# Will this change to a Trainium2 kernel pass its check?

The kernel runs 3 model parts in a row (ditl, santa, persimmon) on the 8 cores of one Trainium2 chip. It is written with Tile and Bass and kept as a source tree under src/, which a build step joins into one file. The check builds it, runs it in the instruction-level simulator with the race detector on, and compares the outputs with a reference. The source before the change passes.

## The change

~~~diff
--- a/src/ditl/attention.py
+++ b/src/ditl/attention.py
@@ -5,26 +5,29 @@
 def unit(env, m, g, h):
     nc, c, index = env.nc, env.consts, 2 * g + h
     lo, free = 64 * h, 64 - 64 * h
-    queries = slice(g * 512, (g + 1) * 512)
+    queries = m.q[:, h, g].rearrange("p r i -> p (r i)")
+    keys = m.k[:, h].rearrange("p r t -> p (r t)")
     def score(i):
         def f(pair):
-            q = m.q[lo : lo + 64, h, (4 * g + i) * 128 : (4 * g + i + 1) * 128]
+            q = queries[lo : lo + 64, i * 128 : (i + 1) * 128]
             for b in range(2):
-                last = nc.tensor.matmul(pair[:, b, :], q, m.k[lo : lo + 64, h, b * 512 : (b + 1) * 512], start=True, stop=True)
+                last = nc.tensor.matmul(pair[:, b, :], q, keys[lo : lo + 64, b * 512 : (b + 1) * 512], start=True, stop=True)
             return last, pair.rearrange("p b f -> p (b f)"), m.mw[:, index, free + i : free + i + 1]
         return f
     def key(j):
         def f(bank):
-            last = nc.tensor.matmul(bank, m.k[:, h, j * 128 : (j + 1) * 128], m.q[:, h, queries], start=True, stop=True)
+            last = nc.tensor.matmul(bank, keys[:, j * 128 : (j + 1) * 128], queries, start=True, stop=True)
             return last, bank, m.pt[:, index % 2, j, :]
         return f
     def turn(t):
         return nc.tensor.transpose(t, m.mw[:, index, :], c.ident[:])
     def shift(t):
-        out = m.q[free : free + 64, h, queries].rearrange("p (b f) -> p b f", b=4)
+        out = queries[free : free + 64].rearrange("p (b f) -> p b f", b=4)
         src = t[free : free + 64].unsqueeze(1).broadcast_to([64, 4, 128])
         return nc.vector.tensor_tensor(out=out, in0=src, in1=c.blocks[free : free + 64], op=MUL)
     def weigh(j, bank):
+        if index + j == 0:
+            env.stream.go(nc.tensor)
         for i in range(4):
             last = nc.tensor.matmul(bank[:, 65 * i : 65 * i + 65], m.pt[:, index % 2, j, i * 128 : (i + 1) * 128], m.v[:, j, h, :],
                                     start=j == 0 and i == 0, stop=j == 7, skip_group_check=True)
--- a/src/ditl/layer.py
+++ b/src/ditl/layer.py
@@ -5,13 +5,13 @@
 from src.santa import weights as santa_weights
 def start(env):
     nc, m = env.nc, env.ditl
+    weights.mod(env)
+    mod.load(env, m)
     for i, (p, n, rows) in enumerate(tokens.own_rows(env.ins["ditl_x"], env.pid)):
         (nc.sync, nc.scalar)[i % 2].dma_start(out=m.x[p : p + n, :], in_=rows)
-    mod.load(env, m)
-    weights.mod(env)
-    weights.qkv(env)
+    weights.q(env, (0,))
     pack = columns.Pack(m.rows)
-    for name in ("b_q", "b_k", "b_v", "b_up"):
+    for name in ("b_q", "b_k", "b_up"):
         pack.load(nc.scalar, name, env.ins["ditl_" + name])
     qkv.load(env, m)
     out.load(env, m)
@@ -19,29 +19,42 @@
 def run(env):
     nc, tc = env.nc, env.tc
     m = env.ditl = env.arena.table("a", plan.TABLE)
-    with tc.collective(replica_groups=ALL, shared_outs=[m.hs0[:], m.hs1[:], m.modrow[:], m.mixes[:]], sems=4) as cc:
+    landing = [m.modrow[:], m.q[0:64, 0], m.q[64:128, 1], m.k[0:64, 0], m.k[64:128, 1], m.v[:, :, :, 0:64], m.mixes[:]]
+    with tc.collective(replica_groups=ALL, shared_outs=landing, sems=5) as cc:
         pack = start(env)
         c = consts.build(env)
-        ln.first(env, m)
-        exchange.gather(cc, 0, m.hs0[:], m.xt0[:], "R p k i -> S p R k i")
-        exchange.gather(cc, 1, m.hs1[:], m.xt1[:], "R p k i -> S p R k i")
         mod.compute(env, m)
-        exchange.gather(cc, 2, m.modrow[:], m.own_rows[:].unsqueeze(1), "R i o f -> S o R i f")
+        exchange.gather(cc, 0, m.modrow[:], m.own_rows[:].unsqueeze(1), "R i o f -> S o R i f")
+        turned = ln.first(env, m)
+        pack.turn(nc, env.arena.bank(7), c.ident)
+        pack.out(nc, m.bias[:], "b_q", "b_k")
+        pack.out(nc, m.bup[:], "b_up", "b_up")
         qkv.prepare(env, m)
-        pack.turn(nc, env.arena.bank(7), c.ident)
-        pack.out(nc, m.bias[:], "b_q", "b_v")
-        pack.out(nc, m.bup[:], "b_up", "b_up")
+        env.stream.hold()
+        weights.q(env, (1,))
+        weights.k(env)
+        weights.v(env)
+        mod.spread(env, m)
+        ln.scale_first(env, m, turned)
+        for i, (name, own, dst) in enumerate((("q", m.qo, m.q), ("k", m.ko, m.k))):
+            qkv.turned(env, m, name, own, 8 * i, i)
+            for h in range(2):
+                rows, last = slice(64 * h, 64 * h + 64), h == 1
+                if i == 0:
+                    exchange.scatter(cc, 1, dst[rows, h], own[rows].rearrange("p s (g i) -> p s g i", g=2), "R p S g i -> S p g R i", wait=last, acquire=dst[:])
+                else:
+                    exchange.scatter(cc, 2, dst[rows, h], own[rows], "R p S t -> S p R t", wait=last, acquire=dst[:])
+        qkv.values(env, m)
+        exchange.scatter(cc, 3, m.v[:, :, :, 0:64], m.vo[:].rearrange("p s (h f) -> p s h f", h=2), "R p S h f -> S p R h f", acquire=m.v[:])
         env.stream.hold()
         weights.out(env)
-        weights.up(env, range(0, 7))
-        mod.spread(env, m)
-        qkv.run(env, m)
-        weights.up(env, range(7, 8))
+        weights.up(env, range(0, 5))
         out.base(env, m, m.x, 0, m.bo)
         attention.run(env, m)
         for g, mix in enumerate((m.mix0, m.mix1)):
-            exchange.scatter(cc, 3, m.mixes[:, :, g, :], mix[:], "R p (S i) -> S p R i", wait=g == 1, acquire=m.mixes[:])
+            exchange.scatter(cc, 4, m.mixes[:, :, g, :], mix[:], "R p (S i) -> S p R i", wait=g == 1, acquire=m.mixes[:])
     env.stream.hold()
+    weights.up(env, range(5, 8))
     weights.down(env, range(0, 2))
     out.run(env, m)
     weights.down(env, range(2, 4))
--- a/src/ditl/ln.py
+++ b/src/ditl/ln.py
@@ -2,46 +2,39 @@
 from src.common.section import section
 from src.common.types import ACT, ADD, BF16, MUL
 from src.ditl import config as cfg
+def turned(env, m, s, x):
+    nc, c = env.nc, env.consts
+    n = norm.normalise(nc, s, m.xn[:], x[:], m.work, 2, cfg.EPS, c.minus_half)
+    nc.tensor.wait_ge(s.dve.sem, n)
+    banks = [env.arena.bank(2 + k // 4).bitcast(BF16)[:, (k % 4) * 128 : (k % 4 + 1) * 128] for k in range(8)]
+    return banks, list(norm.turn(nc, s, banks, [m.xn[:, k * 128 : (k + 1) * 128] for k in range(8)], c.ident[:]))
+def modulated(env, m, s, out, banks, first):
+    nc = env.nc
+    for k in range(8):
+        scale, shift = (m.cols[:, i + k : i + k + 1] for i in (first, first + 8))
+        if k < 4:
+            s.dve.up(nc.vector.tensor_scalar(out=out[:, k, :], in0=banks[k], scalar1=scale, scalar2=shift, op0=MUL, op1=ADD))
+        else:
+            s.act.up(nc.scalar.activation(out[:, k, :], banks[k], ACT.Identity, bias=shift, scale=scale))
 def first(env, m):
     nc, c = env.nc, env.consts
     with section(env, "a_ln1") as s:
         for i in range(2):
             norm.stats(nc, s, m.x[:, i * 512 : (i + 1) * 512], m.work, i)
-        n = norm.normalise(nc, s, m.xn[:], m.x[:], m.work, 2, cfg.EPS, c.minus_half)
-        nc.tensor.wait_ge(s.dve.sem, n)
-        banks = [env.arena.bank(k // 4).bitcast(BF16)[:, (k % 4) * 128 : (k % 4 + 1) * 128] for k in range(8)]
-        a, b = norm.turn(nc, s, banks, [m.xn[:, k:1024:8] for k in range(8)], c.ident[:])
-        for eng, up, n, lo, copy in ((nc.vector, s.dve, a, 0, nc.vector.tensor_copy), (nc.scalar, s.act, b, 4, nc.scalar.copy)):
-            src = env.arena.bank(lo // 4).bitcast(BF16)[:, 0:512].rearrange("p (k g i) -> p k g i", k=4, g=2)
-            eng.wait_ge(s.pe.sem, n)
-            for g, xt in enumerate((m.xt0, m.xt1)):
-                up.up(copy(xt[:, lo : lo + 4, :], src[:, :, g, :]))
-                s.free(up, xt)
-        s.free(s.dve, m.x, m.xn, m.work, c.minus_half, *env.arena.banks(0, 1))
-        s.free(s.act, *env.arena.banks(0, 1))
-        s.free(s.pe, c.ident, m.xn)
+        banks, _ = turned(env, m, s, m.x)
+        s.free(s.dve, m.x, m.xn, m.work, c.minus_half)
+        s.free(s.pe, c.ident, m.xn, *env.arena.banks(2))
         s.free(s.pool, m.work, c.minus_half)
-def modulate(env, m, s, g):
-    nc, hs = env.nc, (m.hs0, m.hs1)[g]
-    for k in range(8):
-        out = m.ht[:, k, g * 512 : (g + 1) * 512].rearrange("p (r i) -> p r i", r=8)
-        scale, shift = (m.cols[:, c + k : c + k + 1] for c in (cfg.C_SCALE1, cfg.C_SHIFT1))
-        if k < 6:
-            yield s.dve, s.dve.up(nc.vector.tensor_scalar(out=out, in0=hs[:, :, k, :], scalar1=scale, scalar2=shift, op0=MUL, op1=ADD))
-        else:
-            yield s.act, s.act.up(nc.scalar.activation(out, hs[:, :, k, :], ACT.Identity, bias=shift, scale=scale))
+    return banks
+def scale_first(env, m, banks):
+    with section(env, "a_ln1b") as s:
+        modulated(env, m, s, m.h, banks, cfg.C_SCALE1)
+        s.free(s.dve, m.h, m.cols, *env.arena.banks(2))
+        s.free(s.act, m.h, m.cols, *env.arena.banks(2))
 def second(env, m, s):
-    nc, c = env.nc, env.consts
-    n = norm.normalise(nc, s, m.xn[:], m.x1[:], m.work, 2, cfg.EPS, c.minus_half)
-    nc.tensor.wait_ge(s.dve.sem, n)
-    banks = [env.arena.bank(2 + k // 4).bitcast(BF16)[:, (k % 4) * 128 : (k % 4 + 1) * 128] for k in range(8)]
-    a, b = norm.turn(nc, s, banks, [m.xn[:, k * 128 : (k + 1) * 128] for k in range(8)], c.ident[:])
+    nc = env.nc
+    banks, (a, b) = turned(env, m, s, m.x1)
     nc.vector.wait_ge(s.pe.sem, a)
     nc.scalar.wait_ge(s.pe.sem, b)
-    for k in range(8):
-        scale, shift = (m.cols[:, i + k : i + k + 1] for i in (cfg.C_SCALE2, cfg.C_SHIFT2))
-        if k < 4:
-            s.dve.up(nc.vector.tensor_scalar(out=m.h2[:, k, :], in0=banks[k], scalar1=scale, scalar2=shift, op0=MUL, op1=ADD))
-        else:
-            s.act.up(nc.scalar.activation(m.h2[:, k, :], banks[k], ACT.Identity, bias=shift, scale=scale))
+    modulated(env, m, s, m.h2, banks, cfg.C_SCALE2)
 
--- a/src/ditl/mod.py
+++ b/src/ditl/mod.py
@@ -7,7 +7,7 @@
     nc.scalar.dma_start(out=m.bm[:], in_=ins["ditl_b_mod"][:].rearrange("(t f) -> t f", t=6))
 def compute(env, m):
     nc, c = env.nc, env.consts
-    ps, t = env.arena.bank(2), env.arena.bank(3)
+    ps, t = env.arena.bank(0), env.arena.bank(1)
     ws = [env.stream.get(f"a_mod{j}") for j in range(2)]
     with section(env, "a_mod", 1) as s:
         n = s.act.up(nc.scalar.activation(m.th[:], m.cond[:], ACT.Tanh, scale=0.5))
@@ -24,18 +24,19 @@
         n = s.pe.up(nc.tensor.transpose(t[0 : cfg.MOD, 0:128], m.own[:], c.ident32[:]))
         nc.vector.wait_ge(s.pe.sem, n)
         s.dve.up(nc.vector.tensor_tensor(out=m.own_rows[:], in0=t[0 : cfg.MOD, 0:128], in1=m.bm[:], op=ADD))
-        s.free(s.pe, *ws, m.sc, m.own, c.ident32, *env.arena.banks(2, 3))
-        s.free(s.dve, m.th, m.sc, m.cond, m.own, m.own_rows, m.bm, *env.arena.banks(2, 3))
+        s.free(s.pe, *ws, m.sc, m.own, c.ident32, *env.arena.banks(0))
+        s.free(s.dve, m.th, m.sc, m.cond, m.own, m.own_rows, m.bm, *env.arena.banks(0))
         s.free(s.act, m.th, m.cond)
 def spread(env, m):
     nc, c = env.nc, env.consts
     row = m.modrow[:].rearrange("o r i f -> o (r i f)")
     cols, a = env.arena.bank(0), env.arena
     with section(env, "a_spread", 1) as s:
-        for at, first, step in ((cfg.C_SCALE1, cfg.SCALE1, 8), (cfg.C_SHIFT1, cfg.SHIFT1, 8), (cfg.C_SCALE2, cfg.SCALE2, 1), (cfg.C_SHIFT2, cfg.SHIFT2, 1)):
+        for at, first in ((cfg.C_SCALE1, cfg.SCALE1), (cfg.C_SHIFT1, cfg.SHIFT1), (cfg.C_SCALE2, cfg.SCALE2), (cfg.C_SHIFT2, cfg.SHIFT2)):
             for k in range(8):
-                part = row[:, first + k : first + 1024 : 8] if step == 8 else row[:, first + 128 * k : first + 128 * k + 128]
+                part = row[:, first + 128 * k : first + 128 * k + 128]
                 last = nc.tensor.matmul(cols[:, at + k : at + k + 1], part, c.ones[0:1, 0:1], start=True, stop=True)
+        env.stream.go(nc.tensor)
         nc.vector.wait_ge(s.pe.sem, s.pe.up(last))
         flat = m.cols[:].rearrange("p (a b k) -> p a b k", a=2, b=2)
         src = cols[:, 0:32].rearrange("p (a b k) -> p a b k", a=2, b=2)
@@ -44,11 +45,11 @@
         s.free(s.dve, m.cols)
         for g, first in enumerate((cfg.GATE1, cfg.GATE2)):
             for half in range(2):
-                bank = a.bank(2 + 2 * g + half)
+                bank = a.bank(4 + 2 * g + half)
                 n = s.pe.up(nc.tensor.matmul(bank, c.ones[0:1, :], row[:, first + half * 512 : first + half * 512 + 512], start=True, stop=True))
                 nc.scalar.wait_ge(s.pe.sem, n)
                 s.act.up(nc.scalar.copy(m.gate[:, g, half * 512 : (half + 1) * 512], bank))
-        s.free(s.pe, m.modrow, c.ones, *a.banks(0, 2, 4, 5))
+        s.free(s.pe, m.modrow, c.ones, *a.banks(0, 4, 5, 6, 7))
         s.free(s.dve, *a.banks(0, 1))
-        s.free(s.act, m.gate, *a.banks(2, 4, 5))
+        s.free(s.act, m.gate, *a.banks(4, 5, 6, 7))
 
--- a/src/ditl/plan.py
+++ b/src/ditl/plan.py
@@ -12,16 +12,19 @@
     "th": ([128, 8], F32, A + 9 * KB + 64),
     "sc": ([128, 8], BF16, A + 9 * KB + 96),
     "cols": ([128, 32], F32, A + 9 * KB + 128),
-    "bias": ([128, 3], F32, A + 9 * KB + 256),
-    "bup": ([128, 32], F32, A + 9 * KB + 288),
-    "rows": ([35, 128], BF16, A + 9 * KB + 416),
-    "xt0": ([128, 8, 64], BF16, A + 10 * KB),
-    "xt1": ([128, 8, 64], BF16, A + 11 * KB),
-    "hs0": ([128, 8, 8, 64], BF16, A + 12 * KB),
-    "hs1": ([128, 8, 8, 64], BF16, A + 20 * KB),
-    "ht": ([128, 8, 1024], BF16, A + 28 * KB),
-    "q": ([128, 2, 1024], BF16, A + 44 * KB),
-    "k": ([128, 2, 1024], BF16, A + 48 * KB),
+    "bias": ([128, 16], F32, A + 9 * KB + 256),
+    "bup": ([128, 32], F32, A + 9 * KB + 320),
+    "rows": ([48, 128], BF16, A + 9 * KB + 448),
+    "y": ([128, 1024], BF16, A + 10 * KB),
+    "pt": ([128, 2, 8, 512], BF16, A + 12 * KB),
+    "hid": ([128, 32, 128], BF16, A + 28 * KB),
+    "h": ([128, 8, 128], BF16, A + 28 * KB),
+    "qo": ([128, 8, 128], BF16, A + 30 * KB),
+    "ko": ([128, 8, 128], BF16, A + 32 * KB),
+    "vo": ([128, 8, 128], BF16, A + 34 * KB),
+    "bv": ([128, 1024], BF16, A + 36 * KB),
+    "q": ([128, 2, 2, 8, 64], BF16, A + 44 * KB),
+    "k": ([128, 2, 8, 128], BF16, A + 48 * KB),
     "v": ([128, 8, 2, 65], BF16, A + 52 * KB),
     "mw": ([128, 4, 128], BF16, A + 54 * KB + 256),
     "mixq": ([128, 8, 128], BF16, A + 55 * KB + 256),
@@ -30,15 +33,11 @@
     "mix1": ([128, 512], BF16, A + 59 * KB),
     "mixes": ([128, 8, 2, 64], BF16, A + 60 * KB),
     "h2": ([128, 8, 128], BF16, A + 62 * KB),
-    "bv": ([128, 128], BF16, A + 57 * KB + 512),
     "bo": ([128, 1024], BF16, A + 64 * KB),
     "bd": ([128, 1024], BF16, A + 66 * KB),
     "gate": ([128, 2, 1024], F32, A + 68 * KB),
-    "modrow": ([1, 8, 6, 128], BF16, A + 84 * KB),
     "xg": ([128, 1024], F32, A + 76 * KB),
     "tmp": ([128, 1024], F32, A + 80 * KB),
-    "y": ([128, 1024], BF16, A + 10 * KB),
-    "pt": ([128, 2, 8, 512], BF16, A + 12 * KB),
-    "hid": ([128, 32, 128], BF16, A + 28 * KB),
+    "modrow": ([1, 8, 6, 128], BF16, A + 84 * KB),
 }
 
--- a/src/ditl/qkv.py
+++ b/src/ditl/qkv.py
@@ -1,45 +1,48 @@
 from src.common.section import section
 from src.common.types import ACT, ADD
 from src.common.weights import broadcast
-from src.ditl import ln
 def load(env, m):
-    env.nc.scalar.dma_start(out=m.bv[:], in_=broadcast(env.ins["ditl_b_v"], 128))
+    env.nc.scalar.dma_start(out=m.bv[:], in_=broadcast(env.ins["ditl_b_v"], 1024))
 def prepare(env, m):
     nc = env.nc
     for h, lo in ((0, 64), (1, 0)):
-        nc.vector.memset(m.q[lo : lo + 64, h, :], 0.0)
-        nc.vector.memset(m.k[lo : lo + 64, h, :], 1.0)
-    nc.gpsimd.memset(m.v[:], 1.0)
-    nc.gpsimd.memset(m.mw[:], 0.0)
-def run(env, m):
-    nc, w, a = env.nc, env.stream.get("a_qkv"), env.arena
-    with section(env, "a_qkv") as s:
-        for g in range(2):
-            cols = slice(g * 512, (g + 1) * 512)
-            scaled = list(ln.modulate(env, m, s, g))
-            if g:
-                env.stream.go(nc.vector)
-            banks = [a.bank(2 + 3 * g + i) for i in range(3)]
-            for i in range(2):
+        nc.vector.memset(m.q[lo : lo + 64, h], 0.0)
+        nc.vector.memset(m.k[lo : lo + 64, h], 1.0)
+    nc.vector.memset(m.v[:, :, :, 64:65], 1.0)
+    nc.vector.memset(m.mw[:], 0.0)
+def turned(env, m, name, out, first, which):
+    nc, a = env.nc, env.arena
+    ws = [env.stream.get(f"a_{name}{j}") for j in range(2)]
+    banks = (0, 1) if name == "q" else (4, 5)
+    with section(env, f"a_{name}", which) as s:
+        for half, b in enumerate(banks):
+            ps = a.bank(b)
+            for i in range(4):
                 for k in range(8):
-                    if i == 0:
-                        nc.tensor.wait_ge(scaled[k][0].sem, scaled[k][1])
-                    last = nc.tensor.matmul(banks[i], w[:, i, k, :], m.ht[:, k, cols], start=k == 0, stop=k == 7)
-                n, dst, bias = s.pe.up(last), (m.q, m.k)[i], m.bias[:, i : i + 1]
+                    w = ws[k // 4][:, k % 4, (4 * half + i) * 128 : (4 * half + i + 1) * 128]
+                    last = nc.tensor.matmul(ps[:, i * 128 : (i + 1) * 128], w, m.h[:, k, :], start=k == 0, stop=k == 7)
+            n, pairs = s.pe.up(last), slice(4 * half, 4 * half + 4)
+            bias = m.bias[:, first + 4 * half : first + 4 * half + 4]
+            if half == 0:
                 nc.vector.wait_ge(s.pe.sem, n)
+                s.dve.up(nc.vector.tensor_tensor(out=out[:, pairs, :], in0=ps.rearrange("p (s t) -> p s t", s=4), in1=bias.unsqueeze(2).broadcast_to([128, 4, 128]), op=ADD))
+            else:
                 nc.scalar.wait_ge(s.pe.sem, n)
-                s.dve.up(nc.vector.tensor_scalar_add(dst[0:64, 0, cols], banks[i][0:64], bias[0:64]))
-                s.act.up(nc.scalar.activation(dst[64:128, 1, cols], banks[i][64:128], ACT.Identity, bias=bias[64:128]))
-            for t in range(4):
-                for k in range(8):
-                    tokens = m.ht[:, k, g * 512 + t * 128 : g * 512 + (t + 1) * 128]
-                    last = nc.tensor.matmul(banks[2][:, t * 128 : (t + 1) * 128], tokens, w[:, 2, k, :], start=k == 0, stop=k == 7)
+                for i in range(4):
+                    s.act.up(nc.scalar.activation(out[:, 4 + i, :], ps[:, i * 128 : (i + 1) * 128], ACT.Identity, bias=bias[:, i : i + 1]))
+        s.free(s.pe, m.h, *ws, *a.banks(*banks))
+        s.free(s.dve, out, m.bias, *a.banks(banks[0]))
+        s.free(s.act, out, m.bias, *a.banks(banks[1]))
+def values(env, m):
+    nc, a = env.nc, env.arena
+    ws = [env.stream.get(f"a_v{j}") for j in range(2)]
+    with section(env, "a_v") as s:
+        for half in range(2):
+            ps, cols = a.bank(6 + half), slice(512 * half, 512 * half + 512)
+            for k in range(8):
+                last = nc.tensor.matmul(ps, m.h[:, k, :], ws[k // 4][:, k % 4, cols], start=k == 0, stop=k == 7)
             nc.vector.wait_ge(s.pe.sem, s.pe.up(last))
-            src, bias = banks[2].rearrange("p (t h f) -> p t h f", t=4, h=2), m.bv[:].rearrange("p (h f) -> p h f", h=2)
-            s.dve.up(nc.vector.tensor_tensor(out=m.v[:, 4 * g : 4 * g + 4, :, 0:64], in0=src, in1=bias.unsqueeze(1).broadcast_to([128, 4, 2, 64]), op=ADD))
-            s.free(s.dve, (m.hs0, m.hs1)[g])
-            s.free(s.act, (m.hs0, m.hs1)[g])
-        s.free(s.pe, w, m.ht)
-        s.free(s.dve, m.q, m.k, m.v, m.ht, m.cols, m.bias, m.bv, *a.banks(2, 4, 5, 6, 7))
-        s.free(s.act, m.q, m.k, m.ht, m.cols, m.bias, *a.banks(2, 4, 5, 6, 7))
+            s.dve.up(nc.vector.tensor_tensor(out=m.vo[:, 4 * half : 4 * half + 4, :].rearrange("p s f -> p (s f)"), in0=ps, in1=m.bv[:, cols], op=ADD))
+        s.free(s.pe, m.h, *ws, *a.banks(6, 7))
+        s.free(s.dve, m.vo, m.bv, *a.banks(6, 7))
 
--- a/src/ditl/weights.py
+++ b/src/ditl/weights.py
@@ -1,18 +1,23 @@
-from src.common.weights import interleaved, tiled
+from src.common.weights import tiled
 def mod(env):
     w = env.ins["ditl_w_mod"].rearrange("(p k) c -> p k c", k=8)
     for j in range(2):
-        env.stream.load(f"a_mod{j}", [128, 4, 768], lambda t, j=j: [(t[:], w[:, 4 * j : 4 * j + 4, :])])
-def qkv(env):
-    names = ["ditl_w_q", "ditl_w_k", "ditl_w_v"]
-    env.stream.load("a_qkv", [128, 3, 8, 128], lambda t: [(t[:, i], interleaved(env.ins[n], 0, 1024, 8)) for i, n in enumerate(names)])
+        env.stream.load(f"a_mod{j}", [128, 4, 768], lambda t, j=j: [(t[:], w[:, 4 * j : 4 * j + 4, :])], slot=j)
+def rows(env, name, slots, js=None):
+    for j in js if js is not None else range(len(slots)):
+        env.stream.load(f"a_{name}{j}", [128, 4, 1024], lambda t, j=j: [(t[:], tiled(env.ins[f"ditl_w_{name}"], 4 * j, 4))], slot=slots[j])
+def q(env, js=None):
+    rows(env, "q", (2, 3), js)
+def k(env):
+    rows(env, "k", (4, 5))
+def v(env):
+    rows(env, "v", (6, 7))
 def out(env):
-    for j in range(2):
-        env.stream.load(f"a_o{j}", [128, 4, 1024], lambda t, j=j: [(t[:], tiled(env.ins["ditl_w_o"], 4 * j, 4))])
+    rows(env, "o", (8, 9))
 def up(env, js):
     for j in js:
-        env.stream.load(f"a_up{j}", [128, 8, 512], lambda t, j=j: [(t[:], tiled(env.ins["ditl_w_up"], 0, 8, (512 * j, 512 * j + 512)))])
+        part = (512 * j, 512 * j + 512)
+        env.stream.load(f"a_up{j}", [128, 8, 512], lambda t, part=part: [(t[:], tiled(env.ins["ditl_w_up"], 0, 8, part))], slot=(10, 11, 0, 1, 2, 3, 4, 5)[j])
 def down(env, js):
-    for j in js:
-        env.stream.load(f"a_down{j}", [128, 4, 1024], lambda t, j=j: [(t[:], tiled(env.ins["ditl_w_down"], 4 * j, 4))])
+    rows(env, "down", (6, 7, 8, 9, 10, 11, 0, 1), js)
 
--- a/src/main.py
+++ b/src/main.py
@@ -11,8 +11,6 @@
 def input_shard_spec():
     return {
         "ditl_w_mod": (None, EIGHT), "ditl_b_mod": (EIGHT,),
-        "ditl_w_q": (None, EIGHT), "ditl_w_k": (None, EIGHT), "ditl_w_v": (None, EIGHT),
-        "ditl_b_q": (EIGHT,), "ditl_b_k": (EIGHT,), "ditl_b_v": (EIGHT,),
         "santa_w_q": (None, EIGHT), "santa_b_q": (EIGHT,),
         "santa_w_up": (None, EIGHT), "santa_b_up": (EIGHT,), "santa_w_down": (EIGHT, None),
         **{f"persimmon_w_{n}": (None, EIGHT) for n in "qkvo"}, **{f"persimmon_b_{n}": (EIGHT,) for n in "qkvo"},
--- a/src/persimmon/weights.py
+++ b/src/persimmon/weights.py
@@ -5,10 +5,10 @@
 def values(env, js):
     w = env.ins["persimmon_v_past"].rearrange("b h s d -> (b h s d)").rearrange("(g p f) -> p g f", p=128, f=512)
     for j in js:
-        env.stream.load(f"c_v{j}", [128, 8, 512], lambda t, j=j: [(t[:], w[:, 8 * j : 8 * j + 8, :])], slot=(10, 3, 4)[j])
+        env.stream.load(f"c_v{j}", [128, 8, 512], lambda t, j=j: [(t[:], w[:, 8 * j : 8 * j + 8, :])], slot=(8, 9, 2)[j])
 def projections(env):
     for i, n in enumerate("qkv"):
-        env.stream.load(f"c_w{n}", [128, 16, 256], lambda t, n=n: [(t[:], env.ins[f"persimmon_w_{n}"].rearrange("(p k) c -> p k c", k=16))], slot=(3, 4, 9)[i])
+        env.stream.load(f"c_w{n}", [128, 16, 256], lambda t, n=n: [(t[:], env.ins[f"persimmon_w_{n}"].rearrange("(p k) c -> p k c", k=16))], slot=(9, 2, 3)[i])
 def out(env):
-    env.stream.load("c_o", [128, 16, 256], lambda t: [(t[:], env.ins["persimmon_w_o"].rearrange("(k p) c -> p k c", p=128))], slot=9)
+    env.stream.load("c_o", [128, 16, 256], lambda t: [(t[:], env.ins["persimmon_w_o"].rearrange("(k p) c -> p k c", p=128))], slot=3)
 
--- a/src/santa/weights.py
+++ b/src/santa/weights.py
@@ -1,15 +1,15 @@
 from src.common.weights import tiled
 def projections(env):
     ins, load, shape = env.ins, env.stream.load, dict(p=128, k=8)
-    load("b_kv", [128, 2, 2, 8, 128], lambda t: [(t[:, i], ins[n].rearrange("(h p k) c -> p h k c", **shape)) for i, n in enumerate(("santa_w_k", "santa_w_v"))], slot=9)
-    load("b_q", [128, 2, 8, 256], lambda t: [(t[:], ins["santa_w_q"].rearrange("(h p k) c -> p h k c", **shape))], slot=10)
+    load("b_kv", [128, 2, 2, 8, 128], lambda t: [(t[:, i], ins[n].rearrange("(h p k) c -> p h k c", **shape)) for i, n in enumerate(("santa_w_k", "santa_w_v"))], slot=2)
+    load("b_q", [128, 2, 8, 256], lambda t: [(t[:], ins["santa_w_q"].rearrange("(h p k) c -> p h k c", **shape))], slot=3)
 def out(env, js):
     for j in js:
-        env.stream.load(f"b_o{j}", [128, 2, 2048], lambda t, j=j: [(t[:], tiled(env.ins["santa_w_o"], 2 * j, 2))], slot=(11, 0, 1, 2, 3, 4, 9, 10)[j])
+        env.stream.load(f"b_o{j}", [128, 2, 2048], lambda t, j=j: [(t[:], tiled(env.ins["santa_w_o"], 2 * j, 2))], slot=(4, 5, 6, 7, 8, 9, 2, 3)[j])
 def up(env):
     for j in range(4):
-        env.stream.load(f"b_up{j}", [128, 4, 1024], lambda t, j=j: [(t[:], tiled(env.ins["santa_w_up"], 4 * j, 4))], slot=5 + j)
+        env.stream.load(f"b_up{j}", [128, 4, 1024], lambda t, j=j: [(t[:], tiled(env.ins["santa_w_up"], 4 * j, 4))], slot=(10, 11, 0, 1)[j])
 def down(env):
     for j in range(4):
-        env.stream.load(f"b_down{j}", [128, 2, 2048], lambda t, j=j: [(t[:], tiled(env.ins["santa_w_down"], 2 * j, 2))], slot=(11, 0, 1, 2)[j])
+        env.stream.load(f"b_down{j}", [128, 2, 2048], lambda t, j=j: [(t[:], tiled(env.ins["santa_w_down"], 2 * j, 2))], slot=(4, 5, 6, 7)[j])
 
~~~

## Review

In run of src/ditl/layer.py the diff keeps one of three exchange.gather calls, that of modrow, and adds q, k and v scatters through exchange.scatter with an acquire argument, those of q and k with wait=last. The question is where these two are defined, and which other lines of src call them or use collective semaphores.

~~~text
$ grep -rnE 'exchange|def gather|def scatter|collective\(|cc\.|acquire' src
src/ditl/layer.py:1:from src.common import columns, consts, exchange, tokens
src/ditl/layer.py:22:    with tc.collective(replica_groups=ALL, shared_outs=[m.hs0[:], m.hs1[:], m.modrow[:], m.mixes[:]], sems=4) as cc:
src/ditl/layer.py:26:        exchange.gather(cc, 0, m.hs0[:], m.xt0[:], "R p k i -> S p R k i")
src/ditl/layer.py:27:        exchange.gather(cc, 1, m.hs1[:], m.xt1[:], "R p k i -> S p R k i")
src/ditl/layer.py:29:        exchange.gather(cc, 2, m.modrow[:], m.own_rows[:].unsqueeze(1), "R i o f -> S o R i f")
src/ditl/layer.py:43:            exchange.scatter(cc, 3, m.mixes[:, :, g, :], mix[:], "R p (S i) -> S p R i", wait=g == 1, acquire=m.mixes[:])
src/ditl/layer.py:57:    with tc.collective(replica_groups=ALL, shared_outs=[env.y0_all[:, :, :]], sems=1) as cc:
src/ditl/layer.py:58:        exchange.gather(cc, 0, env.y0_all[:, :, :], m.y[:], "R p f -> S R p f")
src/common/exchange.py:4:def _land(cc, slot, inc, wait, acquire, sources=()):
src/common/exchange.py:8:        cc.wait_inc(cc.sems[slot], Due.total.pop(key), acquire=[acquire], acquire_for_writing=list(sources))
src/common/exchange.py:9:def gather(cc, slot, dst, src, pattern, wait=True, acquire=None):
src/common/exchange.py:10:    inc = cc.remote_dma_broadcast_einops(dst, src, remote_sem=cc.sems[slot], repeat=pattern)
src/common/exchange.py:11:    _land(cc, slot, inc, wait, dst if acquire is None else acquire)
src/common/exchange.py:12:def scatter(cc, slot, dst, src, pattern, wait=True, acquire=None, **sizes):
src/common/exchange.py:13:    inc = cc.remote_dma_broadcast_einops(dst, src, remote_sem=cc.sems[slot], rearrange=pattern, sizes=sizes or None)
src/common/exchange.py:14:    _land(cc, slot, inc, wait, dst if acquire is None else acquire)
src/common/exchange.py:16:    inc = cc.remote_dma_broadcast_einops(dst, src, remote_sem=cc.sems[slot], reduce=pattern, op=ADD, sizes=sizes or None)
src/santa/layer.py:1:from src.common import exchange, tokens
src/santa/layer.py:9:    with tc.collective(replica_groups=ALL, shared_outs=[m.xs0[:], m.xs1[:], m.kvs[:], m.mixes[:]], sems=4) as cc:
src/santa/layer.py:11:        exchange.gather(cc, 0, m.xs1[:], m.xt[:, 1], "R p k i -> S p R k i")
src/santa/layer.py:12:        exchange.gather(cc, 1, m.xs0[:], m.xt[:, 0], "R p k i -> S p R k i")
src/santa/layer.py:14:        exchange.gather(cc, 2, m.kvs[:], m.kv[:], "R p k t -> S p R k t")
src/santa/layer.py:22:            exchange.scatter(cc, 3, m.mixes[:, :, :, 64 * g : 64 * g + 48], mix[:], "R p h (S i) -> S p R h i", wait=g == 0, acquire=m.mixes[:])
src/santa/layer.py:26:    with tc.collective(replica_groups=ALL, shared_outs=[m.h2s0[:], m.h2s1[:]], sems=2) as cc:
src/santa/layer.py:28:        exchange.gather(cc, 0, m.h2s1[:], m.h2[:, 1], "R p k i -> S p R k i")
src/santa/layer.py:29:        exchange.gather(cc, 1, m.h2s0[:], m.h2[:, 0], "R p k i -> S p R k i")
src/santa/layer.py:36:        with tc.collective(replica_groups=ALL, shared_outs=[z[:] for z in zs], sems=4) as cc:
src/santa/layer.py:41:                exchange.scatter(cc, nb, zs[nb][:], (m.part0, m.part1)[nb % 2][:], "R (S i) t f -> S (R i) t f", i=16)
src/santa/layer.py:47:        with tc.collective(replica_groups=ALL, shared_outs=[dst[:, :, :]], sems=1) as cc:
src/santa/layer.py:48:            exchange.gather(cc, 0, dst[:, :, :], m.y[rows], "R p f -> S R p f")
src/persimmon/layer.py:1:from src.common import exchange
src/persimmon/layer.py:15:    with tc.collective(replica_groups=ALL, shared_outs=[m.hs[:]], sems=1) as cc:
src/persimmon/layer.py:16:        exchange.gather(cc, 0, m.hs[:], m.h[:], "R p k t -> S p R k t")
src/persimmon/layer.py:25:    with tc.collective(replica_groups=ALL, shared_outs=[m.mixes[:], m.ys[:]], sems=2) as cc:
src/persimmon/layer.py:26:        exchange.gather(cc, 0, m.mixes[:], m.mix[:], "R p k t -> S p R k t")
src/persimmon/layer.py:28:        exchange.gather(cc, 1, m.ys[:], m.y[:], "R p f -> S p R f")
~~~

The helpers are gather and scatter in src/common/exchange.py, lines 9 and 12; both end in _land at line 4, which pops a total from Due.total. The question, from that result, is what the key of Due.total is and what happens to the increment when wait is False, since the new q and k scatters wait once for two transfers.

~~~text
$ cat -n src/common/exchange.py | sed -n '1,20p'
1	from src.common.types import ADD
2	class Due:
3	    total = {}
4	def _land(cc, slot, inc, wait, acquire, sources=()):
5	    key = (id(cc), slot)
6	    Due.total[key] = Due.total.get(key, 0) + inc
7	    if wait:
8	        cc.wait_inc(cc.sems[slot], Due.total.pop(key), acquire=[acquire], acquire_for_writing=list(sources))
9	def gather(cc, slot, dst, src, pattern, wait=True, acquire=None):
10	    inc = cc.remote_dma_broadcast_einops(dst, src, remote_sem=cc.sems[slot], repeat=pattern)
11	    _land(cc, slot, inc, wait, dst if acquire is None else acquire)
12	def scatter(cc, slot, dst, src, pattern, wait=True, acquire=None, **sizes):
13	    inc = cc.remote_dma_broadcast_einops(dst, src, remote_sem=cc.sems[slot], rearrange=pattern, sizes=sizes or None)
14	    _land(cc, slot, inc, wait, dst if acquire is None else acquire)
15	def reduce(cc, slot, dst, src, pattern, **sizes):
16	    inc = cc.remote_dma_broadcast_einops(dst, src, remote_sem=cc.sems[slot], reduce=pattern, op=ADD, sizes=sizes or None)
17	    _land(cc, slot, inc, True, dst, [src])
~~~

The key is the collective and slot, and increments without a wait are summed until one wait pops them. The question, from lines 8, 10 and 13 of that file, is where the library defines wait_inc with its acquire argument, remote_dma_broadcast_einops and the collective with its shared_outs and sems arguments.

~~~text
$ grep -rnE 'def (wait_inc|remote_dma_broadcast|remote_dma_broadcast_einops|collective)\b|shared_outs|acquire_for_writing' lib/concourse
(library or docs, not printed)
~~~

The grep pointed to lib/concourse/tile.py, with the collective's contract near line 629, its wait_inc at 727 and the broadcast at 952. The question, from those hits, is what the contract orders before a remote write into a shared output.

~~~text
$ cat -n lib/concourse/tile.py | sed -n '622,700p'
(library or docs, not printed)
~~~

The question is which scatter in src/ditl/layer.py goes without its own wait, and whether its lines show which engine waits.

~~~text
$ cat -n src/ditl/layer.py | sed -n '1,70p'
1	from src.common import columns, consts, exchange, tokens
2	from src.common.types import ALL
3	from src.ditl import attention, ffn, ln, mod, out, plan, qkv, weights
4	from src.santa import layer as santa
5	from src.santa import weights as santa_weights
6	def start(env):
7	    nc, m = env.nc, env.ditl
8	    for i, (p, n, rows) in enumerate(tokens.own_rows(env.ins["ditl_x"], env.pid)):
9	        (nc.sync, nc.scalar)[i % 2].dma_start(out=m.x[p : p + n, :], in_=rows)
10	    mod.load(env, m)
11	    weights.mod(env)
12	    weights.qkv(env)
13	    pack = columns.Pack(m.rows)
14	    for name in ("b_q", "b_k", "b_v", "b_up"):
15	        pack.load(nc.scalar, name, env.ins["ditl_" + name])
16	    qkv.load(env, m)
17	    out.load(env, m)
18	    return pack
19	def run(env):
20	    nc, tc = env.nc, env.tc
21	    m = env.ditl = env.arena.table("a", plan.TABLE)
22	    with tc.collective(replica_groups=ALL, shared_outs=[m.hs0[:], m.hs1[:], m.modrow[:], m.mixes[:]], sems=4) as cc:
23	        pack = start(env)
24	        c = consts.build(env)
25	        ln.first(env, m)
26	        exchange.gather(cc, 0, m.hs0[:], m.xt0[:], "R p k i -> S p R k i")
27	        exchange.gather(cc, 1, m.hs1[:], m.xt1[:], "R p k i -> S p R k i")
28	        mod.compute(env, m)
29	        exchange.gather(cc, 2, m.modrow[:], m.own_rows[:].unsqueeze(1), "R i o f -> S o R i f")
30	        qkv.prepare(env, m)
31	        pack.turn(nc, env.arena.bank(7), c.ident)
32	        pack.out(nc, m.bias[:], "b_q", "b_v")
33	        pack.out(nc, m.bup[:], "b_up", "b_up")
34	        env.stream.hold()
35	        weights.out(env)
36	        weights.up(env, range(0, 7))
37	        mod.spread(env, m)
38	        qkv.run(env, m)
39	        weights.up(env, range(7, 8))
40	        out.base(env, m, m.x, 0, m.bo)
41	        attention.run(env, m)
42	        for g, mix in enumerate((m.mix0, m.mix1)):
43	            exchange.scatter(cc, 3, m.mixes[:, :, g, :], mix[:], "R p (S i) -> S p R i", wait=g == 1, acquire=m.mixes[:])
44	    env.stream.hold()
45	    weights.down(env, range(0, 2))
46	    out.run(env, m)
47	    weights.down(env, range(2, 4))
48	    santa.load(env)
49	    ffn.up(env, m)
50	    weights.down(env, range(4, 6))
51	    santa_weights.projections(env)
52	    weights.down(env, range(6, 8))
53	    ffn.down(env, m)
54	    santa.early(env)
55	def finish(env):
56	    tc, m = env.tc, env.ditl
57	    with tc.collective(replica_groups=ALL, shared_outs=[env.y0_all[:, :, :]], sems=1) as cc:
58	        exchange.gather(cc, 0, env.y0_all[:, :, :], m.y[:], "R p f -> S R p f")
59	    for p, n, rows in tokens.all_rows(env.outs[0]):
60	        env.nc.sync.dma_start(out=rows.rearrange("i r f -> r i f"), in_=env.y0_all[:, p : p + n, :])
~~~

Those lines of src/ditl/layer.py show two holds, at 34 and 44, each followed by weight loads, and do not show the waiting engine; the wait question stays open. Hazards: stream slots reused early, section counts, aliased tiles h, qo, ko, vo and hid, bank reads without a wait. The question, from env.stream.hold, go and s.free in the diff, is where stream, section, arena and norm are defined.

~~~text
$ grep -rnE '^class |def (hold|go|get|load|section|bank|banks|table|free|up|turn|normalise|stats|build)\b' src/common
src/common/norm.py:2:def stats(nc, s, x, work, i):
src/common/norm.py:4:def normalise(nc, s, out, x, work, groups, eps, minus_half, rows=slice(0, 128)):
src/common/norm.py:15:def turn(nc, s, banks, cols, ident):
src/common/section.py:3:class Count:
src/common/section.py:6:    def up(self, inst, by=1):
src/common/section.py:10:class Section:
src/common/section.py:15:    def free(self, count, *tensors, at=None):
src/common/section.py:18:def section(env, name, which=0):
src/common/arena.py:4:class Arena:
src/common/arena.py:18:    def table(self, layer, rows):
src/common/arena.py:23:    def bank(self, i, n=1):
src/common/arena.py:25:    def banks(self, *which):
src/common/arena.py:27:class Table:
src/common/groups.py:1:class Groups:
src/common/stream.py:4:class Stream:
src/common/stream.py:9:    def hold(self):
src/common/stream.py:11:    def go(self, engine):
src/common/stream.py:14:    def load(self, name, shape, srcs, slot=None, eng=None):
src/common/stream.py:28:    def get(self, name):
src/common/consts.py:21:def build(env):
src/common/columns.py:2:class Pack:
src/common/columns.py:5:    def load(self, eng, name, vector):
src/common/columns.py:10:    def turn(self, nc, bank, ident):
src/common/env.py:3:class Env:
src/common/exchange.py:2:class Due:
src/common/attend.py:3:class Unit:
src/common/attend.py:6:class Pipeline:
src/common/attend.py:20:    def turn(self, unit, k):
~~~

The result placed Stream at src/common/stream.py lines 4 to 28, Section in section.py and Arena in arena.py. The question, from the Stream line of that result and the explicit slot arguments in the diff, is how many slots exist and what hold and go order.

~~~text
$ cat -n src/common/stream.py | sed -n '1,40p'
1	from src.common.types import BF16, KB
2	SLOT = 8 * KB
3	SLOTS = 12
4	class Stream:
5	    def __init__(self, env, base):
6	        self.env, self.base, self.next, self.loads = env, base, 0, {}
7	        self.sems = [env.tc.alloc_semaphore(f"slot{i}") for i in range(SLOTS)]
8	        self.gate, self.held, self.opened, self.passed = env.tc.alloc_semaphore("gate"), 0, 0, 0
9	    def hold(self):
10	        self.held += 1
11	    def go(self, engine):
12	        self.opened += 1
13	        engine.nop().then_inc(self.gate, 1)
14	    def load(self, name, shape, srcs, slot=None, eng=None):
15	        slot = self.next % SLOTS if slot is None else slot
16	        self.next = slot + 1
17	        t = self.env.arena.place(f"w_{name}", shape, BF16, self.base + slot * SLOT)
18	        parts, done = srcs(t), {}
19	        with self.env.tc.tile_critical(name=f"load_{name}", done=done):
20	            if self.passed < self.held:
21	                self.passed = self.held
22	                self.env.nc.sync.wait_ge(self.gate, self.held)
23	            for view, src in parts:
24	                (eng or self.env.nc.sync).dma_start(out=view, in_=src).then_inc(self.sems[slot], 16)
25	            done[(self.sems[slot], 16 * len(parts))] = [t[:]]
26	        self.loads[name] = t
27	        return t
28	    def get(self, name):
29	        return self.loads[name]
~~~

There are 12 slots of 8 KB with one semaphore each, loads queue on nc.sync, and a held load waits for the gate to reach the hold count. The question, from lines 9 to 20 there, is where the holds, go calls and loads stand.

~~~text
$ grep -rnE 'stream\.(hold|go|load)\(|weights\.[a-z]+\(env|^ALL|santa\.(load|early)\(|def (load|early|run|finish)\(env' src
src/ditl/layer.py:11:    weights.mod(env)
src/ditl/layer.py:12:    weights.qkv(env)
src/ditl/layer.py:19:def run(env):
src/ditl/layer.py:34:        env.stream.hold()
src/ditl/layer.py:35:        weights.out(env)
src/ditl/layer.py:36:        weights.up(env, range(0, 7))
src/ditl/layer.py:39:        weights.up(env, range(7, 8))
src/ditl/layer.py:44:    env.stream.hold()
src/ditl/layer.py:45:    weights.down(env, range(0, 2))
src/ditl/layer.py:47:    weights.down(env, range(2, 4))
src/ditl/layer.py:48:    santa.load(env)
src/ditl/layer.py:50:    weights.down(env, range(4, 6))
src/ditl/layer.py:51:    santa_weights.projections(env)
src/ditl/layer.py:52:    weights.down(env, range(6, 8))
src/ditl/layer.py:54:    santa.early(env)
src/ditl/layer.py:55:def finish(env):
src/ditl/mod.py:4:def load(env, m):
src/ditl/attention.py:48:def run(env, m):
src/ditl/weights.py:5:        env.stream.load(f"a_mod{j}", [128, 4, 768], lambda t, j=j: [(t[:], w[:, 4 * j : 4 * j + 4, :])])
src/ditl/weights.py:8:    env.stream.load("a_qkv", [128, 3, 8, 128], lambda t: [(t[:, i], interleaved(env.ins[n], 0, 1024, 8)) for i, n in enumerate(names)])
src/ditl/weights.py:11:        env.stream.load(f"a_o{j}", [128, 4, 1024], lambda t, j=j: [(t[:], tiled(env.ins["ditl_w_o"], 4 * j, 4))])
src/ditl/weights.py:14:        env.stream.load(f"a_up{j}", [128, 8, 512], lambda t, j=j: [(t[:], tiled(env.ins["ditl_w_up"], 0, 8, (512 * j, 512 * j + 512)))])
src/ditl/weights.py:17:        env.stream.load(f"a_down{j}", [128, 4, 1024], lambda t, j=j: [(t[:], tiled(env.ins["ditl_w_down"], 4 * j, 4))])
src/ditl/qkv.py:5:def load(env, m):
src/ditl/qkv.py:14:def run(env, m):
src/ditl/qkv.py:21:                env.stream.go(nc.vector)
src/ditl/out.py:6:def load(env, m):
src/ditl/out.py:20:def run(env, m):
src/ditl/out.py:29:                env.stream.go(nc.tensor)
src/common/types.py:13:ALL = [list(range(CORES))]
src/santa/layer.py:5:def run(env):
src/santa/layer.py:15:        env.stream.hold()
src/santa/layer.py:16:        weights.out(env, (4, 5, 6, 7))
src/santa/layer.py:23:    env.stream.hold()
src/santa/layer.py:24:    weights.up(env)
src/santa/layer.py:30:    env.stream.hold()
src/santa/layer.py:31:    weights.down(env)
src/santa/layer.py:50:def load(env):
src/santa/layer.py:54:def early(env):
src/santa/layer.py:59:    weights.out(env, range(4))
(66 lines in all)
~~~

In src/ditl the old go calls are at qkv.py 21 and out.py 29, of which the diff drops the first; the diff adds one in spread and one in weigh, so three holds in src/ditl meet three go calls. In ditl the out and up loads take their old slots plus 5 modulo 12, mod keeps 0 and 1, and q, k and v take 2 to 7; persimmon's stay open. The question, from arena.place and banks(0) in compute, is how tiles and banks are placed.

~~~text
$ cat -n src/common/arena.py | sed -n '1,50p'
1	from src.common.types import F32, KB, P
2	SLAB = 207 * KB
3	BANK = 512
4	class Arena:
5	    def __init__(self, nc, stack):
6	        self.nc = nc
7	        self.base = -(-nc.sbuf_base // 32) * 32
8	        self.slab = stack.enter_context(nc.sbuf_tensor("slab", [P, SLAB // 4], F32))
9	        assert nc.sbuf_base == self.base + SLAB
10	        pairs = [nc.alloc_psum_tensor(f"pair{i}", [P, 2, BANK], F32) for i in range(2)]
11	        self.psum = [pairs[0], pairs[0], pairs[1], pairs[1], *(nc.alloc_psum_tensor(f"bank{i}", [P, 1, BANK], F32) for i in range(4, 8))]
12	    def place(self, name, shape, dtype, at):
13	        size = 4 if dtype == F32 else 2
14	        for d in shape[1:]:
15	            size *= d
16	        assert at % 32 == 0 and at + size <= SLAB, (name, at, size)
17	        return self.nc.alloc_sbuf_tensor_at(name, list(shape), dtype, offset=self.base + at)
18	    def table(self, layer, rows):
19	        out = Table()
20	        for name, (shape, dtype, at) in rows.items():
21	            setattr(out, name, self.place(f"{layer}_{name}", shape, dtype, at))
22	        return out
23	    def bank(self, i, n=1):
24	        return self.psum[i][:, :, :] if n == 2 else self.psum[i][:, i % 2 if i < 4 else 0, :]
25	    def banks(self, *which):
26	        return list({id(self.psum[i]): self.psum[i] for i in which}.values())
27	class Table:
28	    pass
~~~

Arena lines 10 and 11 make banks 0 and 1 one tensor and banks 2 and 3 another, so freeing banks(0) in compute and banks(2) in ln.first covers both members. The question, from the changed slots (8, 9, 2), (9, 2, 3) and 3, is which slots persimmon's loads take and in what order the loads stand there.

~~~text
$ grep -rnE 'stream|weights\.|slot=|w_past|k_past|^def |section\(' src/persimmon
src/persimmon/proj.py:4:def run(env, m):
src/persimmon/proj.py:6:    ws = [env.stream.get(f"c_w{n}") for n in "qkv"]
src/persimmon/proj.py:7:    with section(env, "c_proj", 1) as s:
src/persimmon/layer.py:4:def run(env):
src/persimmon/layer.py:8:    weights.keys(env, m)
src/persimmon/layer.py:9:    weights.projections(env)
src/persimmon/layer.py:10:    weights.values(env, (0,))
src/persimmon/layer.py:19:    weights.values(env, (1, 2))
src/persimmon/layer.py:20:    weights.out(env)
src/persimmon/values.py:3:def run(env, m):
src/persimmon/values.py:8:    with section(env, "c_values", 1) as s:
src/persimmon/values.py:17:            v = env.stream.get(f"c_v{g // 8}")
src/persimmon/ln.py:6:def run(env, m, x):
src/persimmon/ln.py:8:    with section(env, "c_ln") as s:
src/persimmon/weights.py:1:def keys(env, m):
src/persimmon/weights.py:2:    w = env.ins["persimmon_k_past"].rearrange("b h s d -> (b h s d)").rearrange("(g p f) -> p g f", p=128, f=512)
src/persimmon/weights.py:5:def values(env, js):
src/persimmon/weights.py:8:        env.stream.load(f"c_v{j}", [128, 8, 512], lambda t, j=j: [(t[:], w[:, 8 * j : 8 * j + 8, :])], slot=(10, 3, 4)[j])
src/persimmon/weights.py:9:def projections(env):
src/persimmon/weights.py:11:        env.stream.load(f"c_w{n}", [128, 16, 256], lambda t, n=n: [(t[:], env.ins[f"persimmon_w_{n}"].rearrange("(p k) c -> p k c", k=16))], slot=(3, 4, 9)[i])
src/persimmon/weights.py:12:def out(env):
src/persimmon/weights.py:13:    env.stream.load("c_o", [128, 16, 256], lambda t: [(t[:], env.ins["persimmon_w_o"].rearrange("(k p) c -> p k c", p=128))], slot=9)
src/persimmon/scores.py:3:def run(env, m):
src/persimmon/scores.py:5:    with section(env, "c_scores", 1) as s:
src/persimmon/prepare.py:4:def load(env, m):
src/persimmon/prepare.py:15:def coefficients(env, m):
src/persimmon/rotate.py:4:def run(env, m):
src/persimmon/rotate.py:11:    with section(env, "c_rotate") as s:
src/persimmon/softmax.py:4:def run(env, m):
src/persimmon/softmax.py:8:    with section(env, "c_softmax") as s:
src/persimmon/out.py:5:def base(env, m):
src/persimmon/out.py:8:def run(env, m):
src/persimmon/out.py:9:    nc, a, w = env.nc, env.arena, env.stream.get("c_o")
src/persimmon/out.py:11:    with section(env, "c_out") as s:
src/persimmon/keys.py:4:def turn(env, m, j, banks=(0, 1, 2, 3)):
src/persimmon/keys.py:6:    with section(env, f"c_keys{j}", j % 2) as s:
~~~

Those lines show persimmon's stream loads with explicit slots; projections and v0 come first, then v1, v2 and c_o, and the renaming 3 to 9, 4 to 2, 9 to 3, 10 to 8 is one to one. The question, from section in the diff, is what which selects and how counts carry across sections and into Tile's waits.

~~~text
$ cat -n src/common/section.py | sed -n '1,45p'
1	from contextlib import contextmanager
2	ENGINES = ("pe", "act", "dve", "pool", "sp")
3	class Count:
4	    def __init__(self, sem):
5	        self.sem, self.n = sem, 0
6	    def up(self, inst, by=1):
7	        inst.then_inc(self.sem, by)
8	        self.n += by
9	        return self.n
10	class Section:
11	    def __init__(self, sems, done):
12	        self.done = done
13	        for name, sem in zip(ENGINES, sems):
14	            setattr(self, name, Count(sem))
15	    def free(self, count, *tensors, at=None):
16	        self.done.setdefault((count.sem, count.n if at is None else at), []).extend(t[:] for t in tensors)
17	@contextmanager
18	def section(env, name, which=0):
19	    done = {}
20	    s = Section(env.sems[which], done)
21	    with env.tc.tile_critical(name=name, done=done):
22	        yield s
23	        for e in ENGINES:
24	            c = getattr(s, e)
25	            if c.n:
26	                done.setdefault((c.sem, c.n), [])
~~~

section.py shows that which selects a semaphore set, that a section counts from zero, and that free hands Tile's critical the count reached at its call, or the one given as at, and line 26 the final counts. The question left from src/common/exchange.py line 8, which calls the wait_inc found at lib/concourse/tile.py 727, is what acquiring a tile larger than its landing orders, and on which engine.

~~~text
$ cat -n lib/concourse/tile.py | sed -n '727,806p'
(library or docs, not printed)
~~~

Those lines say, for a wait on one of the block's own slots without block_collective: later accesses of the acquired tile by this core are held until the arrivals, a later write of this core to an SBUF write block that the tile also occupies is held too, and the marker executes nothing itself. Earlier writes are left out, so the memset of v column 64 beside remote landings stays open. The question for the check is whether it reports that as a data race.

## Verdict

1. The change makes q, k and v from each core's own tokens and scatters them by remote DMA straight into m.q, m.k and m.v. Before, local engines wrote those tiles.
2. Counts: src/common/exchange.py 5-8 sums both q halves, and both k halves, into one wait on the whole tile.
3. Stream: three holds in src/ditl meet the go calls in spread, weigh and out.py 29. Slots of santa and of ditl's out and up loads are the old ones plus 5 modulo 12; ditl's mod keeps 0 and 1, its q, k and v take 2 to 7, and persimmon's are renamed one to one. No blocked load appears.
4. Banks: arena.py 10-11 pairs banks 0, 1 and 2, 3, so the shorter free lists cover them. Sections count from zero and hand final counts to Tile.
5. The heaviest risk is m.v. A row has 65 BF16 values, 130 bytes, of which peers write 128; the DVE memset writes the last two. Runs and memset bytes are neighbours and likely share SBUF write blocks. The old code had local writers alone.
6. wait_inc orders later accesses, not this memset. A peer's v send needs this core's own_rows, which DVE makes in compute, ahead of prepare; no line read orders the memset before the landing.
7. Open: the block size, the detector's granularity, the limit on sems and the first lines of plan.py were not read. A data race is likely.

Forecast: data race.

## The check

~~~text
tile_stack_ditl_santa_persimmon.py: 47 modules, 1540 lines
E   concourse.bass_interp.WorkerRaceCondition: Worker process crashed during simulation: 2 (exit code 1), 3 (exit code 1), 4 (exit code 1), 5 (exit code 1), 6 (exit code 1), 7 (exit code 1), 8 (exit code 1)
E   Worker 2 raised bass_rust.RaceCondition: Multi-core race on timed_kernel/a_v_124: prior op issued by core 1, current op issued by core 6 (detected on core 1)
E   WRITE(timed_kernel/a_v_124) without proper synchronization with prior op WRITE(timed_kernel/a_v_124) which is core 1 DVE instruction #26, but this WRITE is only synchronized with core 1 DVE instructions through #14.
E   The two writes touch different bytes of one aligned 4-byte SBUF block, which the hardware read-modify-writes as a unit.
E   Prior Instruction I-313 : DVE Memset wait:S[DMAHOSTGEN0_88]>=16 out=[dt.bfloat16@timed_kernel/a_v_124_set+64:[[1040, 128], [65, 16]]] mode=Const constant=16256  update:S[DVE_88]++1 layer=timed_kernel
E   Current Instruction I-588 :  PL RemoteDMABroadcastHostgenTriggerAnt wait:S[DVE_88]>=17 out=[dt.bfloat16@timed_kernel/a_v_124_set:[[1040, 128], [65, 16], [1, 64]]] in=[dt.bfloat16@timed_kernel/a_vo_120_set:[[1024, 128], [1, 1024]]] contiguous_bytes=128 remote_sem=127 remote_sem_name=collective_3_88 local_sem_update=SyncUpdate(sync_type='semaphore', id=145, ant_name='DMAHOSTGEN2_88', update_mode='sem-add-imm', update_value=16, update_reg=None) src_stride_d=256 src_stride_i=262144 src_stride_j=128 dst_stride_s=260 dst_stride_i=262144 dst_stride_j=130 dim_i=128 dim_j=2 dst_shared=False cce=0 cce_dtype=0 replica_group_size=8 port_peer_only=False  layer=timed_kernel
E   Prior WRITE AP: PhysicalAccessPattern(ap=[[1040, 128], [65, 16]], offset=64, dtype=dt.bfloat16, dynamic_ap_info=None, memref='timed_kernel/a_v_124', memsetref='timed_kernel/a_v_124_set', shape_register=None, bass_ap=None)
E   Current WRITE AP: PhysicalAccessPattern(ap=[[1040, 128], [65, 2], [1, 64]], offset=780, dtype=dt.bfloat16, dynamic_ap_info=None, memref='timed_kernel/a_v_124', memsetref='timed_kernel/a_v_124_set', shape_register=None, bass_ap=None)
E   Shadow view of prior WRITE:164
E   Shadow view of current WRITE:535
E   Prior Instruction Traceback:
E     File "test_sim_stack_ditl_santa_persimmon.py", line 1161, in test_tile_stack_ditl_santa_persimmon
E       _rtest()
E     File "test_sim_stack_ditl_santa_persimmon.py", line 867, in test_tile_stack_ditl_santa_persimmon
E       _ret = tile_stack_ditl_santa_persimmon_kernel(tc, ins, outs)
E     File "src/main.py:26, in tile_stack_ditl_santa_persimmon_kernel
E       ditl_layer__run(env)
E     File "src/ditl/layer.py:32, in ditl_layer__run
E       ditl_qkv__prepare(env, m)
E     File "src/ditl/qkv.py:11, in ditl_qkv__prepare
E       nc.vector.memset(m.v[:, :, :, 64:65], 1.0)
E   Current Instruction Traceback:
E     File "test_sim_stack_ditl_santa_persimmon.py", line 1161, in test_tile_stack_ditl_santa_persimmon
E       _rtest()
E     File "test_sim_stack_ditl_santa_persimmon.py", line 867, in test_tile_stack_ditl_santa_persimmon
E       _ret = tile_stack_ditl_santa_persimmon_kernel(tc, ins, outs)
E     File "src/main.py:26, in tile_stack_ditl_santa_persimmon_kernel
E       ditl_layer__run(env)
E     File "src/ditl/layer.py:48, in ditl_layer__run
E       common_exchange__scatter(cc, 3, m.v[:, :, :, 0:64], m.vo[:].rearrange("p s (h f) -> p s h f", h=2), "R p S h f -> S p R h f", acquire=m.v[:])
E     File "src/common/exchange.py:13, in common_exchange__scatter
E       inc = cc.remote_dma_broadcast_einops(dst, src, remote_sem=cc.sems[slot], rearrange=pattern, sizes=sizes or None)
E     File "concourse/tile.py", line 989, in remote_dma_broadcast_einops
E     File "concourse/bass.py", line 830, in remote_dma_broadcast_einops
E   (The other workers' errors are in this exception's `raised`, and on stderr.)
1 failed
~~~

## Finding the cause

The run reported a data race: the memset of column 64 of m.v and a peer's v landing touch different bytes of one aligned 4-byte block. A row of 66 values would put each landing on a 4-byte boundary. The question, from m.v in that message, is which lines of src/ditl read or write m.v or rely on 65 columns.

~~~text
$ grep -rnE 'm\.v\b|\b6[5-6]\b|"(v|mw|y)":' src/ditl
src/ditl/layer.py:22:    landing = [m.modrow[:], m.q[0:64, 0], m.q[64:128, 1], m.k[0:64, 0], m.k[64:128, 1], m.v[:, :, :, 0:64], m.mixes[:]]
src/ditl/layer.py:48:        exchange.scatter(cc, 3, m.v[:, :, :, 0:64], m.vo[:].rearrange("p s (h f) -> p s h f", h=2), "R p S h f -> S p R h f", acquire=m.v[:])
src/ditl/plan.py:18:    "y": ([128, 1024], BF16, A + 10 * KB),
src/ditl/plan.py:28:    "v": ([128, 8, 2, 65], BF16, A + 52 * KB),
src/ditl/plan.py:29:    "mw": ([128, 4, 128], BF16, A + 54 * KB + 256),
src/ditl/plan.py:37:    "bd": ([128, 1024], BF16, A + 66 * KB),
src/ditl/attention.py:32:            last = nc.tensor.matmul(bank[:, 65 * i : 65 * i + 65], m.pt[:, index % 2, j, i * 128 : (i + 1) * 128], m.v[:, j, h, :],
src/ditl/attention.py:55:        s.free(s.pe, m.q, m.k, m.v, m.pt, m.mw, m.mixq, c.ident, *env.arena.banks(*range(8)))
src/ditl/qkv.py:11:    nc.vector.memset(m.v[:, :, :, 64:65], 1.0)
~~~

Among the lines the grep lists, plan.py 28 sets 65 columns, attention.py 32 reads whole rows, qkv.py 11 sets column 64, layer.py 48 lands columns 0 to 63. With 66 columns v takes 8 times 2 times 66 times 2, or 2112 bytes, and the next tile starts 2304 bytes after v. The question is whether the check passes.

The detector names the DVE memset at src/ditl/qkv.py line 11 and the scatter at src/ditl/layer.py line 48, both into m.v. Rows of 65 BF16 values take 130 bytes. From the start of a key block's pair of rows, head 0 lands on bytes 0 to 127, the memset writes 128 and 129, and head 1 lands from byte 130. The aligned 4-byte block at 128 thus holds memset bytes and landed bytes; so does the block at 256, with head 1's last bytes and its memset. Hardware rewrites such a block whole. The sender was synchronized with core 1's DVE through instruction 14, the memset is 26, and wait_inc orders later accesses. The change set this off by scattering into m.v[:, :, :, 0:64] at 65 columns.

~~~diff
--- a/src/ditl/attention.py
+++ b/src/ditl/attention.py
@@ -29,7 +29,7 @@
         if index + j == 0:
             env.stream.go(nc.tensor)
         for i in range(4):
-            last = nc.tensor.matmul(bank[:, 65 * i : 65 * i + 65], m.pt[:, index % 2, j, i * 128 : (i + 1) * 128], m.v[:, j, h, :],
+            last = nc.tensor.matmul(bank[:, 65 * i : 65 * i + 65], m.pt[:, index % 2, j, i * 128 : (i + 1) * 128], m.v[:, j, h, 0:65],
                                     start=j == 0 and i == 0, stop=j == 7, skip_group_check=True)
         return last
     def norm(s, bank):
--- a/src/ditl/plan.py
+++ b/src/ditl/plan.py
@@ -25,7 +25,7 @@
     "bv": ([128, 1024], BF16, A + 36 * KB),
     "q": ([128, 2, 2, 8, 64], BF16, A + 44 * KB),
     "k": ([128, 2, 8, 128], BF16, A + 48 * KB),
-    "v": ([128, 8, 2, 65], BF16, A + 52 * KB),
+    "v": ([128, 8, 2, 66], BF16, A + 52 * KB),
     "mw": ([128, 4, 128], BF16, A + 54 * KB + 256),
     "mixq": ([128, 8, 128], BF16, A + 55 * KB + 256),
     "rec": ([128, 4, 4], F32, A + 57 * KB + 256),
~~~

The race on m.v should go away, since each landing of 128 bytes and each memset of 2 bytes starts on a multiple of 4 and they share no block. The padding column is read by no matmul. The check likely passes, with q, k and v still scattered straight into their tiles.

~~~text
tile_stack_ditl_santa_persimmon.py: 47 modules, 1540 lines
Relative error of output 0 in the simulator: 2.321e-03
Relative error of output 1 in the simulator: 4.631e-03
Relative error of output 2 in the simulator: 4.878e-03
1 passed
~~~

The fix was run again with one part left out at a time (lines of the changed kernel):
- src/ditl/attention.py:32: needed; without it: E   AssertionError: matmul output free dimension mismatch: expected 66 (rhs free dimension), but got 65
- src/ditl/plan.py:28: needed; without it: E   concourse.bass_interp.WorkerRaceCondition: Worker process crashed during simulation: 1 (exit code 1), 4 (exit code 1), 5 (exit code 1), 7 (exit code 1)

## Why

The changed src/ditl/layer.py line 48 scatters values from peers into columns 0 to 63 of m.v, while src/ditl/qkv.py line 11 sets column 64 by a DVE memset. With 65 BF16 columns a row takes 130 bytes, so memset bytes and landed bytes shared aligned 4-byte blocks. The detector reported core 1's memset, DVE instruction 26, against a write from core 6 that was synchronized with core 1's DVE through instruction 14. With 66 columns, and attention reading 0:65, the check passed; with the plan.py edit left out, a WorkerRaceCondition came back, whose printed line names no tile.

In these runs, with no order added between them, a local memset and remote landings failed where they shared 4-byte blocks of m.v and held where they shared none; before the change, m.v had no remote landings.

Read before the verdict: src/common/exchange.py:1-20, lib/concourse/tile.py:622-700, src/ditl/layer.py:1-70, src/common/stream.py:1-40, src/common/arena.py:1-50, src/common/section.py:1-45, lib/concourse/tile.py:727-806.
